# Will this change to a Trainium2 kernel pass its check?

The kernel runs 3 model parts in a row (sana, mpt1b, qwenmoe) on the 8 cores of one Trainium2 chip. It is written with Tile and Bass and kept as a source tree under src/, which a build step joins into one file. The check builds it, runs it in the instruction-level simulator with the race detector on, and compares the outputs with a reference. The source before the change passes.

## The change

~~~diff
--- a/src/mpt1b/order.py
+++ b/src/mpt1b/order.py
@@ -2,10 +2,10 @@
 from src.common.kit import ACT, BF16, F32, P
 from src.mpt1b import config as cfg, down, output, project, qkv, scores, up, values
 HALF = range(0, 8), range(8, 16)
-def run(kit, shared, first_output, fill, next_load, later):
+def run(kit, shared, first_output, next_load, later):
     live = kit.live
     with kit.exchange.block("mpt", [*buffers(kit), *shared], 17):
-        attention(kit, first_output[0], fill, next_load)
+        attention(kit, first_output[0], next_load)
         products(kit, first_output[1], later)
 def buffers(kit):
     live, mem = kit.live, kit.mem
@@ -17,7 +17,7 @@
     live |= {"x1_m": {}, "ln2_m": {}, "hid_m": {}, "hidT_m": {}, "part_m": {}, "y1_own": {}}
     tiles = mix, *live["h2_m"], *live["stat_m"].values(), *live["recv_m"].values()
     return [*(x[:] for x in tiles), live["y1"][:, :]]
-def attention(kit, first_output, fill, next_load):
+def attention(kit, first_output, next_load):
     live = kit.live
     evac.load_table(kit, ACT.Exp)
     scores.biases(kit)
@@ -40,21 +40,18 @@
     project.product(kit, 1)
     evac.load_table(kit, ACT.Gelu_apprx_tanh)
     project.statistics(kit, 0)
-    fill(kit, range(0, 2))
     project.normalize(kit, 0)
     project.product(kit, 2)
     project.statistics(kit, 1)
-    fill(kit, range(2, 5))
     project.normalize(kit, 1)
     next_load(kit, live["turned"])
-    fill(kit, range(5, 8))
     up.product(kit, 0, 0)
     project.statistics(kit, 2)
     project.normalize(kit, 2)
     up.product(kit, 0, 1)
 def products(kit, first_output, later):
     live = kit.live
-    weights, rows_in, turn_rows, next_qkv, next_sums, load, next_turn, next_scores, next_values, next_project, next_residual, next_finish = later
+    weights, rows_in, turn_keys, turn_rows, next_qkv, next_sums, load, next_turn, next_scores, next_values, next_project, next_residual, next_finish = later
     up.turn(kit, 0, 0)
     up.product(kit, 1, 0)
     first_output(kit, up.turn(kit, 0, 1))
@@ -67,6 +64,7 @@
     output.send_tokens(kit)
     down.product(kit, 1, range(2, 4))
     rows_in(kit)
+    turn_keys(kit, range(0, 8))
     up.product(kit, 2, 0)
     turn_rows(kit)
     up.product(kit, 2, 1)
--- a/src/qwenmoe/plan.py
+++ b/src/qwenmoe/plan.py
@@ -1,6 +1,6 @@
 SPANS = {
     "wqkv_q": ("outer", 0, 24576, 1), "diag_q": ("outer", 24576, 2048, 1), "brow_q": ("outer", 26624, 1536, 1), "turn_q": ("outer", 28160, 256, 1),
-    "v_q": ("proj", 0, 8192, 2), "kT_q": ("acts", 36864, 16448, 1), "k_q": ("early", 0, 8192, 2), "wo_q": ("up", 0, 8192, 1),
+    "v_q": ("proj", 0, 8192, 2), "kT_q": ("acts", 36864, 16448, 1), "k_q": ("proj", 0, 8192, 2), "wo_q": ("up", 0, 8192, 1),
     "parts_q": ("turn", 4032, 4096, 1), "x_q": ("turn", 8128, 4096, 1),
     "pick": ("const", 1504, 32, 1), "mixT_q": ("const", 1600, 64, 1), "vT_q": ("const", 1664, 128, 1), "new_q": ("const", 1792, 128, 1), "gather": ("const", 1920, 64, 1),
     "h_q": ("proj", 24576, 4096, 1), "qkv_part": ("proj", 24576, 1536, 1), "part_q": ("proj", 24576, 4096, 1),
--- a/src/schedule.py
+++ b/src/schedule.py
@@ -9,15 +9,17 @@
     columns = sana.first_half(kit, mpt_loads.attention, small_vectors)
     sana.products(kit, columns, mpt_rows.begin(kit), (mpt_rows.statistics, mpt_rows.normalize))
     mpt_loads.projection(kit, kit.live["turned"])
-    qwen_loads.cached(kit, "k")
     mpt_loads.mlp_up(kit)
     shared = rows_in.begin(kit) + sana_output.begin(kit)
-    later = (qwen_weights, rows_in.normalize, rows_in.turn, qkv.product, qkv.add_up, qwen_loads.output, qkv.turn,
+    later = (qwen_loads.projections, rows_in.normalize, cache.turn_keys, rows_in.turn, qkv.product, qkv.add_up, last_weights, qkv.turn,
              scores.run, values.run, project.run, project.residual, project.finish)
-    mpt.run(kit, shared, (sana_output.send, sana_output.store), cache.turn_keys, mpt_loads.mlp_down, later)
-def qwen_weights(kit, after):
-    qwen_loads.projections(kit, after)
+    mpt.run(kit, shared, (sana_output.send, sana_output.store), down_and_keys, later)
+def down_and_keys(kit, after):
+    mpt_loads.mlp_down(kit, after)
+    qwen_loads.cached(kit, "k")
+def last_weights(kit):
     qwen_loads.cached(kit, "v")
+    qwen_loads.output(kit)
 def small_vectors(kit):
     return vectors.columns(kit, mpt_loads.columns(kit.ins) + qwen_loads.columns(kit.ins)), mpt_loads.slopes(kit)
 
~~~

## Review

The diff moves the k_q tile from region "early" to region "proj", where v_q also stands, and moves the load of K and the turning of keys to later points. This read opens src/mpt1b/order.py, the file of the first hunks. In which order do the loads, rows_in, turn_rows and next_values stand in products before the change?

~~~text
$ cat -n src/mpt1b/order.py | sed -n '20,99p'
20	def attention(kit, first_output, fill, next_load):
21	    live = kit.live
22	    evac.load_table(kit, ACT.Exp)
23	    scores.biases(kit)
24	    qkv.product(kit, 0)
25	    first_output(kit)
26	    qkv.turn(kit, 0)
27	    qkv.product(kit, 1, HALF[0])
28	    scores.rows(kit, 0)
29	    qkv.product(kit, 1, HALF[1])
30	    qkv.turn(kit, 1)
31	    values.mix(kit, 0)
32	    qkv.product(kit, 2, HALF[0])
33	    scores.rows(kit, 1)
34	    qkv.product(kit, 2, HALF[1])
35	    values.mix(kit, 1)
36	    qkv.turn(kit, 2)
37	    scores.rows(kit, 2)
38	    project.product(kit, 0)
39	    values.mix(kit, 2)
40	    project.product(kit, 1)
41	    evac.load_table(kit, ACT.Gelu_apprx_tanh)
42	    project.statistics(kit, 0)
43	    fill(kit, range(0, 2))
44	    project.normalize(kit, 0)
45	    project.product(kit, 2)
46	    project.statistics(kit, 1)
47	    fill(kit, range(2, 5))
48	    project.normalize(kit, 1)
49	    next_load(kit, live["turned"])
50	    fill(kit, range(5, 8))
51	    up.product(kit, 0, 0)
52	    project.statistics(kit, 2)
53	    project.normalize(kit, 2)
54	    up.product(kit, 0, 1)
55	def products(kit, first_output, later):
56	    live = kit.live
57	    weights, rows_in, turn_rows, next_qkv, next_sums, load, next_turn, next_scores, next_values, next_project, next_residual, next_finish = later
58	    up.turn(kit, 0, 0)
59	    up.product(kit, 1, 0)
60	    first_output(kit, up.turn(kit, 0, 1))
61	    down.product(kit, 0, range(4))
62	    up.product(kit, 1, 1)
63	    up.turn(kit, 1, 0)
64	    up.turn(kit, 1, 1)
65	    down.product(kit, 1, range(0, 2))
66	    weights(kit, down.finish(kit, 0))
67	    output.send_tokens(kit)
68	    down.product(kit, 1, range(2, 4))
69	    rows_in(kit)
70	    up.product(kit, 2, 0)
71	    turn_rows(kit)
72	    up.product(kit, 2, 1)
73	    next_qkv(kit)
74	    load(kit)
75	    up.turn(kit, 2, 0)
76	    down.finish(kit, 1)
77	    up.turn(kit, 2, 1)
78	    next_sums(kit)
79	    down.product(kit, 2, range(0, 2))
80	    next_turn(kit)
81	    next_scores(kit)
82	    down.product(kit, 2, range(2, 4))
83	    output.send(kit, (0, 1))
84	    next_values(kit)
85	    next_project(kit)
86	    next_residual(kit)
87	    down.finish(kit, 2)
88	    output.send(kit, (2,))
89	    next_finish(kit)
~~~

In the old products, weights stands at line 66, rows_in at 69, turn_rows at 71, load at 74, next_values at 84. With the change, K loads inside next_load at line 49 and V at line 74. This read opens src/qwenmoe/plan.py, the second file of the diff. What else do its SPANS put in "proj", "acts" and "early", and what frees or places them?

~~~text
$ cat -n src/qwenmoe/plan.py | sed -n '1,50p'
1	SPANS = {
2	    "wqkv_q": ("outer", 0, 24576, 1), "diag_q": ("outer", 24576, 2048, 1), "brow_q": ("outer", 26624, 1536, 1), "turn_q": ("outer", 28160, 256, 1),
3	    "v_q": ("proj", 0, 8192, 2), "kT_q": ("acts", 36864, 16448, 1), "k_q": ("early", 0, 8192, 2), "wo_q": ("up", 0, 8192, 1),
4	    "parts_q": ("turn", 4032, 4096, 1), "x_q": ("turn", 8128, 4096, 1),
5	    "pick": ("const", 1504, 32, 1), "mixT_q": ("const", 1600, 64, 1), "vT_q": ("const", 1664, 128, 1), "new_q": ("const", 1792, 128, 1), "gather": ("const", 1920, 64, 1),
6	    "h_q": ("proj", 24576, 4096, 1), "qkv_part": ("proj", 24576, 1536, 1), "part_q": ("proj", 24576, 4096, 1),
7	    "y2_q": ("proj", 28672, 4096, 1), "turn_b": ("proj", 28672, 1024, 1), "hT_q": ("acts", 53312, 1024, 1),
8	    "qe_q": ("acts", 53312, 514, 1), "qp_q": ("acts", 53888, 514, 1), "vrow_q": ("acts", 54432, 512, 1), "turned_q": ("acts", 54944, 1024, 1),
9	    "turn_a": ("acts", 55968, 1024, 1), "own_q": ("acts", 56992, 256, 1), "pT_q": ("acts", 57248, 512, 1),
10	}
~~~

SPANS places v_q at proj offset 0, 8192, 2, the span the change gives k_q too. None of the ten lines shows what frees or places them. This read opens src/qwenmoe/loads.py, following qwen_loads.cached in the src/schedule.py hunk. On which queue do K and V load, into how many tiles, and with what wait?

~~~text
$ cat -n src/qwenmoe/loads.py | sed -n '1,50p'
1	from src.common.kit import BF16, P
2	from src.qwenmoe import config as cfg
3	def columns(ins):
4	    return [("g_a_q", ins["qwenmoe_g_a"], cfg.STEPS)]
5	def projections(kit, after):
6	    live, mem, ins = kit.live, kit.mem, kit.ins
7	    live["wqkv_q"] = w = mem.place("wqkv_q", [P, 3, cfg.STEPS, cfg.OWN], BF16)
8	    live["brow_q"] = b = mem.place("brow_q", [1, 3 * cfg.OWN], BF16)
9	    live["turn_q"] = t = mem.place("turn_q", [cfg.SEQS, 2, 64], BF16)
10	    n = cfg.OWN
11	    kit.stream.load(w, [(w[:, j], ins[f"qwenmoe_w_{x}"].rearrange("(p t) n -> p t n", p=P)) for j, x in enumerate("qkv")], after=after)
12	    kit.stream.load(b, [], [(b[:, j * n:(j + 1) * n], ins[f"qwenmoe_b_{x}"][None, :]) for j, x in enumerate("qkv")])
13	    kit.stream.load(t, [], [(t[:, j, :], ins[f"qwenmoe_{x}"][:, :].to_broadcast([cfg.SEQS, 64])) for j, x in enumerate(("cos", "sin"))])
14	    live["diag_q"] = d = mem.place("diag_q", [P, cfg.PAIRS, cfg.PAIRS], BF16)
15	    kit.nc.gpsimd.memset(d[:], 0.0)
16	    live["hT_q"] = hT = mem.place("hT_q", [P, cfg.STEPS, cfg.LANE], BF16)
17	    kit.nc.gpsimd.memset(hT[:], 0.0)
18	def cached(kit, name):
19	    live, src = kit.live, kit.ins[f"qwenmoe_{name}_past"]
20	    live[f"{name}_q"] = {}
21	    for h in range(cfg.HEADS):
22	        tile = kit.mem.place(f"{name}_q", [P, cfg.SEQS, 2, P], BF16)
23	        kit.stream.load(tile, [(tile[:].rearrange("p b t e -> p b (t e)"), src[:, h].rearrange("b (p t) e -> p b (t e)", t=2))])
24	        live[f"{name}_q"] |= {h * cfg.SEQS + b: tile[:, b] for b in range(cfg.SEQS)}
25	def output(kit):
26	    live, mem = kit.live, kit.mem
27	    live["wo_q"] = wo = mem.place("wo_q", [P, cfg.HEADS, cfg.WIDTH], BF16)
28	    kit.stream.load(wo, [(wo[:], kit.ins["qwenmoe_w_o"].rearrange("(h p) n -> p h n", p=P))])
~~~

The ten lines of src/qwenmoe/plan.py did not show what frees or places the spans. This read opens src/qwenmoe/cache.py, following cache.turn_keys in the src/schedule.py hunk. Which tiles does turn_keys read and write, on which engines, and does it release k_q at its end?

~~~text
$ cat -n src/qwenmoe/cache.py | sed -n '1,40p'
1	from src.common import evac, transpose
2	from src.common.kit import BF16, P
3	from src.qwenmoe import config as cfg
4	def turn_keys(kit, groups):
5	    if groups[0] == 0:
6	        kit.live["kT_q"] = kit.mem.place("kT_q", [P, cfg.PAIRS, cfg.PAST + 1], BF16)
7	    keys, kT = kit.live["k_q"], kit.live["kT_q"]
8	    for g in groups:
9	        bank = transpose.blocks(kit, [keys[j][:, t, :] for j in range(4 * g, 4 * g + 4) for t in (0, 1)], "keys")
10	        evac.copy(kit, kT[:, 4 * g:4 * g + 4, 0:cfg.PAST].rearrange("p j (t s) -> p j t s", t=2),
11	                  bank[:].rearrange("p (j t) s -> p j t s", t=2), "act" if g % 2 else "dve")
~~~

Lines 18-24 of src/qwenmoe/loads.py place one tile per head and load it through kit.stream with no after. Lines 4-11 of src/qwenmoe/cache.py transpose k_q into kT_q by a bank and release nothing. Which lines of src define place, the regions and the stream's load, and which spans name "proj", "acts" or "early"?

~~~text
$ grep -rnE 'def place|class |def load\b|def load\(|def stream|add_dep|"proj"|"acts"|"early"|release|def region' src
src/mpt1b/plan.py:2:    "wqkv_m": ("proj", 0, 24576, 1), "wo_m": ("proj", 24576, 8192, 1), "wdn_m": ("early", 0, 8192, 4), "wup_m": ("up", 0, 8192, 4),
src/mpt1b/plan.py:8:    "hT_m": ("early", 18432, 12288, 1), "mixall_m": ("acts", 0, 12288, 1), "h2all_m": ("acts", 12288, 4096, 3), "alibi": ("acts", 55296, 3072, 1),
src/mpt1b/plan.py:9:    "hid_m": ("acts", 0, 1024, 4), "hidT_m": ("acts", 4096, 1024, 6), "part_m": ("proj", 16384, 4096, 2), "recv_m": ("acts", 24576, 4096, 3),
src/qwenmoe/plan.py:3:    "v_q": ("proj", 0, 8192, 2), "kT_q": ("acts", 36864, 16448, 1), "k_q": ("early", 0, 8192, 2), "wo_q": ("up", 0, 8192, 1),
src/qwenmoe/plan.py:6:    "h_q": ("proj", 24576, 4096, 1), "qkv_part": ("proj", 24576, 1536, 1), "part_q": ("proj", 24576, 4096, 1),
src/qwenmoe/plan.py:7:    "y2_q": ("proj", 28672, 4096, 1), "turn_b": ("proj", 28672, 1024, 1), "hT_q": ("acts", 53312, 1024, 1),
src/qwenmoe/plan.py:8:    "qe_q": ("acts", 53312, 514, 1), "qp_q": ("acts", 53888, 514, 1), "vrow_q": ("acts", 54432, 512, 1), "turned_q": ("acts", 54944, 1024, 1),
src/qwenmoe/plan.py:9:    "turn_a": ("acts", 55968, 1024, 1), "own_q": ("acts", 56992, 256, 1), "pT_q": ("acts", 57248, 512, 1),
src/sana/plan.py:3:    "wkv_s": ("early", 0, 6912, 3), "wq_s": ("early", 20736, 3456, 3), "h2all_s": ("acts", 0, 18432, 1),
src/sana/plan.py:4:    "x_s": ("acts", 0, 4480, 4), "mixall_s": ("up", 0, 18432, 1),
src/sana/plan.py:5:    "hT_s": ("acts", 18432, 18432, 1), "hidall_s": ("acts", 18432, 18432, 1),
src/sana/plan.py:6:    "k_s": ("acts", 36864, 2304, 1), "v_s": ("acts", 39168, 2304, 1), "xres_s": ("acts", 41472, 2240, 1), "bo_s": ("acts", 43712, 576, 1),
src/sana/plan.py:7:    "state_s": ("acts", 44288, 832, 1), "q_s": ("acts", 45120, 576, 3), "qT_s": ("acts", 46848, 768, 3), "mixed_s": ("acts", 49152, 576, 3),
src/common/kit.py:11:class Kit:
src/common/arena.py:8:    ("proj", 32896),
src/common/arena.py:10:    ("early", 32768),
src/common/arena.py:11:    ("acts", 58368),
src/common/arena.py:31:class Arena:
src/common/arena.py:45:    def place(self, name, shape, dtype):
src/common/stream.py:4:class Stream:
src/common/stream.py:11:    def load(self, tile, pairs, pool=(), queue=None, after=None, short=False):
src/common/exchange.py:9:class Exchange:
src/common/pipeline.py:3:class Pipeline:
src/build.py:43:class Module:
src/build.py:112:            self.edit(n.lineno, line.index(n.name.encode(), line.index(b"class " if isinstance(n, ast.ClassDef) else b"def ", n.col_offset) + 4), n.name, self.prefix + n.name)
src/build.py:158:def load(name):
src/build.py:181:    def place(name):
~~~

The grep pointed to place at line 45 of src/common/arena.py and put wdn_m at early 0, 8192, 4 and wqkv_m at proj 0, 24576, 1. This read opens src/common/arena.py. When a new tile falls on bytes of an older one, what does place release, and how are the 2 slots of k_q and of v_q treated?

~~~text
$ cat -n src/common/arena.py | sed -n '1,75p'
1	from concourse import mybir
2	BYTES = {mybir.dt.float32: 4, mybir.dt.bfloat16: 2, mybir.dt.int32: 4}
3	TOTAL = 212858
4	SIZES = (
5	    ("const", 2048),
6	    ("small", 2048),
7	    ("outer", 30336),
8	    ("proj", 32896),
9	    ("up", 32768),
10	    ("early", 32768),
11	    ("acts", 58368),
12	    ("rows", 8128),
13	    ("turn", 12736),
14	)
15	COMMON = {
16	    "ident": ("const", 0, 256, 1), "mask": ("const", 256, 256, 1), "ones": ("const", 512, 256, 1), "rows": ("const", 768, 256, 1),
17	    "block_cols": ("const", 1024, 160, 1), "cols": ("const", 1184, 160, 1), "cols_raw": ("small", 1600, 96, 1), "spare": ("const", 1408, 4, 1), "power": ("const", 1376, 4, 1),
18	    "stats": ("small", 1696, 128, 2), "mv": ("small", 256, 32, 4), "rstd": ("small", 384, 32, 4), "spread": ("small", 512, 32, 4),
19	    "stat_own": ("small", 640, 32, 4), "stat_all": ("rows", 6784, 192, 7),
20	    "soft_top": ("small", 1344, 32, 2), "soft_sum": ("small", 1408, 32, 2), "soft_inv": ("small", 1472, 32, 2), "soft_kept": ("small", 1536, 32, 2),
21	    "x1": ("rows", 0, 1120, 4), "y0": ("rows", 4480, 576, 4),
22	    "turned": ("turn", 0, 768, 3), "normal": ("turn", 2304, 576, 3),
23	}
24	BANK = 2048
25	BANKS = {
26	    "k": (0, 2), "v": (2, 2), "q": (0, 2), "nd": (2, 2),
27	    "mm": (0, 4), "tr": (4, 4),
28	    "ab": (0, 2), "c": (2, 1), "pv": (3, 1), "s": (4, 2), "tr2": (6, 2),
29	    "mm4": (0, 4), "one": (4, 2), "keys": (6, 2),
30	}
31	class Arena:
32	    def __init__(self, ctx, tc, *plans):
33	        first, at = {}, 0
34	        for name, size in SIZES:
35	            first[name], at = at, at + size
36	        assert at <= TOTAL, at
37	        limit = dict(SIZES)
38	        self.spans = {}
39	        for plan in (COMMON, *plans):
40	            for name, (region, offset, size, slots) in plan.items():
41	                assert name not in self.spans and offset + (-(-size // 32) * 32) * slots <= limit[region], name
42	                self.spans[name] = (first[region] + offset, size, slots)
43	        self.pool = ctx.enter_context(tc.sbuf_pool(name="arena", bufs=1))
44	        self.psum = ctx.enter_context(tc.psum_pool(name="banks", bufs=1))
45	    def place(self, name, shape, dtype):
46	        at, size, slots = self.spans[name]
47	        need = BYTES[dtype]
48	        for n in shape[1:]:
49	            need *= n
50	        assert need <= size, (name, need, size)
51	        return self.pool.tile(list(shape), dtype, name=name, tag=name, offset=at, bufs=slots)
52	    def bank(self, kind, shape, dtype=mybir.dt.float32):
53	        first, slots = BANKS[kind]
54	        whole = self.psum.tile([128, BANK // BYTES[dtype]], dtype, name=kind, tag=kind, offset=first * BANK, bufs=slots)
55	        return shaped(whole, shape)
56	def shaped(whole, shape):
57	    n = 1
58	    for x in shape[1:]:
59	        n *= x
60	    part = whole[:shape[0], 0:n]
61	    return part if len(shape) == 2 else part.rearrange("p (a b) -> p a b", b=shape[2])
~~~

Lines 45-51 of src/common/arena.py pass offset and bufs to pool.tile and show no release; k_q and v_q each ask for 8192 times 2 bytes at proj 0. This read opens src/common/stream.py, named by kit.stream.load in src/qwenmoe/loads.py. Which queue do the loads share, what does after wait on, and can V's load block one behind it?

~~~text
$ cat -n src/common/stream.py | sed -n '1,60p'
1	from src.common import order
2	RING, POOL_RING = 14, 6
3	SHORT = 1024
4	class Stream:
5	    def __init__(self, tc):
6	        self.tc, self.nc, self.turn, self.pool_turn = tc, tc.nc, 0, 0
7	        self.ring = [tc.alloc_semaphore(f"stream{i}") for i in range(RING)]
8	        self.pool_ring = [tc.alloc_semaphore(f"pool_stream{i}") for i in range(POOL_RING)]
9	    def store(self, dst, src):
10	        return self.nc.sync.dma_start(out=dst, in_=src, max_dma_last_dim=SHORT)
11	    def load(self, tile, pairs, pool=(), queue=None, after=None, short=False):
12	        if short:
13	            pairs = [(dst[:, s], src[:, s]) for dst, src in pairs for s in range(dst.shape[1])]
14	        done = {}
15	        if pairs:
16	            sem = self.ring[self.turn % RING]
17	            self.turn += 1
18	            done[sem, 16 * len(pairs)] = [tile]
19	        if pool:
20	            pool_sem = self.pool_ring[self.pool_turn % POOL_RING]
21	            self.pool_turn += 1
22	            done[pool_sem, 16 * len(pool)] = [tile]
23	        with self.tc.tile_critical(name="load", done=done):
24	            if after is not None:
25	                order.behind(self.tc, None, after)
26	            for dst, src in pairs:
27	                more = {"max_dma_last_dim": SHORT} if short else {}
28	                (queue or self.nc.sync).dma_start(out=dst, in_=src, **more).then_inc(sem, 16)
29	            for dst, src in pool:
30	                with self.nc.allow_non_contiguous_dma("vectors of a few hundred values"):
31	                    self.nc.gpsimd.dma_start(out=dst, in_=src).then_inc(pool_sem, 16)
~~~

The pairs of a load take one of 14 ring semaphores in turn and go to nc.sync unless a queue is given; entries given as pool take one of 6 others and go to nc.gpsimd. The argument after becomes an order.behind inside tile_critical. The change moves loads in the trace, which shifts their places in the ring. Lines 11-28 do not settle whether V blocks a load. Which lines of lib/concourse define done on tile_critical and the tile's offset and overlap release?

~~~text
$ grep -rnE 'def tile_critical|done[:=].*sem|overlap.*(tile|slot|offset|tag)|offset.*(tag|overlap|release)|reuse.*semaphore|semaphore.*reuse' lib/concourse
(library or docs, not printed)
~~~

The grep pointed to tile_critical at line 849 of lib/concourse/tile_rust.pyi, to an overlap message at line 3614 of tile_autobufs.py, and to a line on offset at 77 of tensor_handle.pyi. This read takes the first. How must a later load that names the same ring semaphore in done be ordered behind the earlier one?

~~~text
$ cat -n lib/concourse/tile_rust.pyi | sed -n '849,915p'
(library or docs, not printed)
~~~

Lines 849-855 of lib/concourse/tile_rust.pyi give only the signature of done; the ring's reuse stays undecided. The acts lines printed for src/mpt1b/plan.py end at 36864, save alibi at 55296; kT_q spans 36864 to 53312. Which src lines open the banks that "keys" shares, read k_q, kT_q and v_q, or call stream.load?

~~~text
$ grep -rnE '\.bank\(|\.blocks\(|"(k|v|kT)_q"\]|stream\.load\(' src
src/mpt1b/down.py:12:        return mem.bank("mm4", [P, 512]), steps, engine, lambda bank: evac.copy(kit, part[:, at], bank, engine)
src/mpt1b/down.py:18:    bank = mem.bank("one", [P, cfg.OWN])
src/mpt1b/values.py:7:    out = mem.bank("pv", [P, cfg.HEADS, P])
src/mpt1b/values.py:10:        turned = transpose.blocks(kit, [p[:, b * P:(b + 1) * P] for b in range(i + 1)], "tr2")
src/mpt1b/project.py:6:    bank = mem.bank("one", [P, cfg.OWN])
src/mpt1b/up.py:10:    kit.pipeline.run([(kit.mem.bank("mm4", [P, 512]), steps, "act", gelu)], [live["h2_m"][i], *live["wup_tiles"]], [hid])
src/mpt1b/up.py:15:    out = transpose.blocks(kit, [hid[:, t::4] for t in range(4)], "tr2")
src/mpt1b/scores.py:18:        bank = mem.bank("s", [P, n])
src/mpt1b/loads.py:12:    kit.stream.load(w, [(w[:, j].rearrange("p (c j) n -> p c (j n)", j=2), pairs_of(ins[f"mpt1b_w_{x}"])) for j, x in enumerate("qkv")])
src/mpt1b/loads.py:15:    kit.stream.load(wo, [(wo[:], steps_of(kit.ins["mpt1b_w_o"]))], after=after)
src/mpt1b/loads.py:21:        kit.stream.load(up, [(up[:].rearrange("p (c j) n -> p c (j n)", j=2), src[:, c:c + 2, :])], short=True)
src/mpt1b/loads.py:29:        kit.stream.load(down, [(down[:], src[:, s // 4, s % 4:s % 4 + 2, :])], after=after if s == 0 else None)
src/mpt1b/loads.py:34:    kit.stream.load(raw, [], [(raw[:], kit.ins["mpt1b_slope"][None, :].to_broadcast([P, cfg.HEADS]))])
src/mpt1b/qkv.py:9:        live["ab_m"][i] = mem.bank("ab", [P, 2 * N]), mem.bank("c", [P, N])
src/mpt1b/qkv.py:21:    bank = transpose.blocks(kit, [live["qk_m"][i][:, b * P:(b + 1) * P] for b in range(4)], "tr2")
src/qwenmoe/values.py:7:    bank = transpose.blocks(kit, [p[:, t * P:(t + 1) * P] for t in (0, 1)], "tr2")
src/qwenmoe/values.py:12:    both = mem.bank("one", [P, P + n])
src/qwenmoe/values.py:17:        matmul.add_up(nc, mix[:, j:j + 1], [(live["v_q"][j][:, t, :], pT[:, t, at:at + 1]) for t in (0, 1)])
src/qwenmoe/project.py:9:        bank = mem.bank("mm4", [P, 512])
src/qwenmoe/project.py:16:    live["sum_q"] = [kit.mem.bank("mm4", [P, 512])[:cfg.SEQS] for _ in range(4)]
src/qwenmoe/rows_in.py:24:        bank = transpose.blocks(kit, [h[:, s::cfg.STEPS] for s in range(first, first + 8)], "tr2")
src/qwenmoe/cache.py:6:        kit.live["kT_q"] = kit.mem.place("kT_q", [P, cfg.PAIRS, cfg.PAST + 1], BF16)
src/qwenmoe/cache.py:7:    keys, kT = kit.live["k_q"], kit.live["kT_q"]
src/qwenmoe/cache.py:9:        bank = transpose.blocks(kit, [keys[j][:, t, :] for j in range(4 * g, 4 * g + 4) for t in (0, 1)], "keys")
src/qwenmoe/scores.py:7:    s = kit.mem.bank("one", [P, cfg.PAST + 1])
src/qwenmoe/scores.py:11:            kit.nc.tensor.matmul(s[lane(g), :], lhsT=live["diag_q"][:, j, :], rhs=live["kT_q"][:, j, :], start=m == 0, stop=m == cfg.EACH - 1)
src/qwenmoe/loads.py:11:    kit.stream.load(w, [(w[:, j], ins[f"qwenmoe_w_{x}"].rearrange("(p t) n -> p t n", p=P)) for j, x in enumerate("qkv")], after=after)
src/qwenmoe/loads.py:12:    kit.stream.load(b, [], [(b[:, j * n:(j + 1) * n], ins[f"qwenmoe_b_{x}"][None, :]) for j, x in enumerate("qkv")])
src/qwenmoe/loads.py:13:    kit.stream.load(t, [], [(t[:, j, :], ins[f"qwenmoe_{x}"][:, :].to_broadcast([cfg.SEQS, 64])) for j, x in enumerate(("cos", "sin"))])
src/qwenmoe/loads.py:23:        kit.stream.load(tile, [(tile[:].rearrange("p b t e -> p b (t e)"), src[:, h].rearrange("b (p t) e -> p b (t e)", t=2))])
src/qwenmoe/loads.py:28:    kit.stream.load(wo, [(wo[:], kit.ins["qwenmoe_w_o"].rearrange("(h p) n -> p h n", p=P))])
src/qwenmoe/qkv.py:9:    qk, v = mem.bank("mm4", [P, 2 * n]), mem.bank("mm4", [P, n])
src/qwenmoe/qkv.py:21:    qk, v = mem.bank("mm4", [P, 2 * n])[:b], mem.bank("mm4", [P, n])[:b]
src/qwenmoe/qkv.py:43:    bank = transpose.blocks(kit, blocks, "tr2")
src/qwenmoe/qkv.py:49:    evac.copy(kit, pairs(live["kT_q"][:, :, cfg.PAST]), bank[:, 2:4, 0:b], "act")
src/sana/states.py:8:        bank = mem.bank("tr", [P, P + 1])
src/sana/mix.py:6:    bank = mem.bank("nd", [P, 3, cfg.WIDE])
src/sana/queries.py:6:    bank = mem.bank("q", [P, cfg.WIN])
src/sana/queries.py:13:    bank = transpose.blocks(kit, [live["q"][i][:, at:at + n] for at, n in cfg.BLOCKS])
src/sana/shares.py:19:    kit.stream.load(raw, [], pairs)
(56 lines in all)
~~~

Of 56 lines 40 were printed: src/qwenmoe/cache.py:7 reads k_q, values.py:17 reads v_q, scores.py:11 reads kT_q, and src/mpt1b/loads.py:15, 21 and 29 load on the ring. The ring's reuse and bank overlap stay undecided. What do the docs say of done semaphores used again, and of tiles given overlapping offsets?

~~~text
$ grep -rnE 'done=|done map|`done`|offset=|overlapping (offset|tile|byte|range|span)|share (the )?(bytes|address|a bank)|used again|tile_critical' docs
(library or docs, not printed)
~~~

The grep pointed to lines 48 and 147 of docs/trainium-docs/programming-models/02-tile.md: tiles with offsets may overlap, the part on a tile's first write is cut off in the grep's line, and the values in done= count from the section's entry. This last read takes lines 118 to 160 there, for the ring of src/common/stream.py. What must hold when a section adds to a semaphore an earlier section used?

~~~text
$ cat -n docs/trainium-docs/programming-models/02-tile.md | sed -n '118,160p'
(library or docs, not printed)
~~~

Line 147 of 02-tile.md says that the values in done= count from the section's entry, and line 157 that increments on a listed semaphore are held back until the section before has completed its count. This is taken to close the ring's reuse. Left open: the bodies of rows_in.normalize, the exchange and transpose.blocks, and the sizes in config were not read. Does the changed kernel build, run without a race and match the reference?

## Verdict

1. K moves from early 0 to proj 0 (8192 x 2) and loads after mlp_down at order.py:49. One turn_keys over groups 0 to 7 follows rows_in at line 69. V moves from line 66 to line 74, before wo_q.
2. Proj: wqkv_m ends at 24576, part_m starts at 16384, and k_q and v_q end at 16384. The qkv products at lines 24-34 are traced before K's load; turn_keys is traced before V's. Arena.place uses offset=, and 02-tile.md:48 says that Tile adds the waits.
3. Acts: kT_q takes 36864 to 53312. The printed acts spans there are Sana's; mpt's recv_m ends at 36864, alibi starts at 55296 and hT_q at 53312. Column PAST (qkv.py:49) and the scores follow turn_keys.
4. Ring: K takes other semaphores of the 14 in stream.py. By 02-tile.md:157 increments on a semaphore listed in done= are held back until the section before has completed its count.
5. Queue, the heaviest risk: on sync, V waits for turn_keys, which needs K. K is ahead of V, and nothing in the order read makes turn_keys need a load behind V, so no cycle appears.
6. Banks: "keys" and "tr2" share (6, 2). up.py:15 and rows_in.py:24 place theirs through transpose.blocks, likely emptied at once. The bodies of transpose.blocks, rows_in.normalize and the exchange were not read, so this stays open, weighed as small.

Forecast: passes.

## The check

~~~text
tile_stack_sana_mpt1b_qwenmoe.py: 50 modules, 1271 lines
Relative error of output 0 in the simulator: 2.831e-03
Relative error of output 1 in the simulator: 4.243e-03
Relative error of output 2 in the simulator: 5.263e-03
1 passed
~~~

## What the pass rests on

The run passed: output errors are 2.831e-03, 4.243e-03 and 5.263e-03. K and V share proj 0, and K is ahead of V in trace order, which is the candidate for a break. Line 48 of 02-tile.md, found by the earlier grep, was cut. Does a later tile on shared bytes wait for reads of the older tile that are traced after it?

~~~text
$ cat -n docs/trainium-docs/programming-models/02-tile.md | sed -n '46,90p'
(library or docs, not printed)
~~~

Line 48 of 02-tile.md makes no exception for reads traced later: where tiles placed with offset= overlap, the first write of a tile comes after the last use of the tiles that were written before it on the same bytes. If V were written first, K's load would wait for the V read at values.py:17. This read opens src/qwenmoe/values.py. Does that read depend on the scores, and so on kT_q?

~~~text
$ cat -n src/qwenmoe/values.py | sed -n '1,30p'
1	from src.common import evac, matmul, transpose
2	from src.common.kit import ALU, BF16, F32, P
3	from src.qwenmoe import config as cfg
4	def run(kit):
5	    live, mem, nc = kit.live, kit.mem, kit.nc
6	    n, (p, new) = cfg.PAIRS, live["p_q"]
7	    bank = transpose.blocks(kit, [p[:, t * P:(t + 1) * P] for t in (0, 1)], "tr2")
8	    pT = mem.place("pT_q", [P, 2, P], BF16)
9	    evac.copy(kit, pT[:], bank[:], "act")
10	    own = mem.place("own_q", [P, P], BF16)
11	    nc.vector.tensor_scalar(own[:], live["ident"][:], new, None, op0=ALU.mult)
12	    both = mem.bank("one", [P, P + n])
13	    spread, mix = both[:, 0:P], both[:, P:]
14	    nc.tensor.matmul(spread, lhsT=live["ones"][:], rhs=own[:], start=True, stop=True)
15	    for j in range(n):
16	        at = cfg.LANE * (j // cfg.EACH) + j % cfg.EACH
17	        matmul.add_up(nc, mix[:, j:j + 1], [(live["v_q"][j][:, t, :], pT[:, t, at:at + 1]) for t in (0, 1)])
18	    lanes = lambda ap, width: ap.rearrange("p (g m) -> p g m", g=cfg.GROUPS)[:, :, 0:width]
19	    part = mem.place("new_q", [P, n], F32)
20	    nc.vector.tensor_tensor(lanes(part[:], cfg.EACH), lanes(live["vT_q"][:], cfg.EACH), lanes(spread, cfg.EACH), op=ALU.mult)
21	    live["mixT_q"] = mixT = mem.place("mixT_q", [P, n], BF16)
22	    nc.vector.tensor_tensor(mixT[:], mix, part[:], op=ALU.add)
~~~

Lines 6-9 of src/qwenmoe/values.py fill pT from p_q, and line 17 multiplies it with v_q; where p_q is made is not shown there. This read opens src/qwenmoe/scores.py, whose line 11 reads kT_q by the earlier grep. Where do the probabilities that values.py turns come from, and do they need the whole of kT_q?

~~~text
$ cat -n src/qwenmoe/scores.py | sed -n '1,40p'
1	from src.common import softmax
2	from src.common.kit import P
3	from src.qwenmoe import config as cfg
4	from src.qwenmoe.qkv import lane
5	def run(kit):
6	    live = kit.live
7	    s = kit.mem.bank("one", [P, cfg.PAST + 1])
8	    for m in range(cfg.EACH):
9	        for g in range(cfg.GROUPS):
10	            j = cfg.EACH * g + m
11	            kit.nc.tensor.matmul(s[lane(g), :], lhsT=live["diag_q"][:, j, :], rhs=live["kT_q"][:, j, :], start=m == 0, stop=m == cfg.EACH - 1)
12	    live["p_q"] = softmax.rows(kit, s[:], P, ("qe_q", "qp_q"), cfg.SCALE, keep=cfg.PAST)
~~~

Lines 6-17 of src/qwenmoe/values.py read p_q into pT_q and multiply with v_q, and scores.py:7-12 makes p_q from kT_q, which cache.py:9-11 fills from k_q. So the last use of V depends on K. Does the kernel still build when V is written on proj 0 ahead of K?

The change puts K and V on the same 16384 bytes of proj, so it rests on the order that K is written and turned before V is written. The patch loads V just ahead of K in down_and_keys. By the rule for offsets K's first write then waits for V's last use, at values.py:17. That use needs p_q, p_q needs kT_q, and kT_q needs K. The circle has no start, so Tile's scheduler should report a deadlock at the build, before any core runs.

~~~diff
--- a/src/schedule.py
+++ b/src/schedule.py
@@ -16,9 +16,9 @@
     mpt.run(kit, shared, (sana_output.send, sana_output.store), down_and_keys, later)
 def down_and_keys(kit, after):
     mpt_loads.mlp_down(kit, after)
+    qwen_loads.cached(kit, "v")
     qwen_loads.cached(kit, "k")
 def last_weights(kit):
-    qwen_loads.cached(kit, "v")
     qwen_loads.output(kit)
 def small_vectors(kit):
     return vectors.columns(kit, mpt_loads.columns(kit.ins) + qwen_loads.columns(kit.ins)), mpt_loads.slopes(kit)
~~~

The build stops with a deadlock from Tile's scheduler: the load of k_q waits for the release of v_q, whose last reader in values.run depends on the keys turned from k_q. No output is compared.

~~~text
tile_stack_sana_mpt1b_qwenmoe.py: 50 modules, 1271 lines
E   concourse.bass_interp.DeadlockException: Deadlock detected!
E   Tile k_q_2884 (needed by I-4592, InstRemoteWaitInc from src/common/stream.py:23) is waiting for a slot of tag 'k_q' (without tag= or offset=, a tile's tag is its name) of pool 'arena' (bufs=2); live tiles on the bytes of that tag's free slots: v_q_2874, v_q_2879.
E   If tiles on the same bytes must be live at the same time, give one of them other bytes, for example with offset= or a larger ring window.
Core 0 deadlocked waiting for tile slot k_q_2884 (space=SB, bytes=1048576, tag=Some("k_q_arena_95")) in I-4592
(cores stuck: [0]; every core's waits and its program are in check.log)
1 failed
~~~

## Why

In src/qwenmoe/plan.py the change puts k_q on proj 0, the bytes of v_q. By 02-tile.md, where SBUF or PSUM tiles placed with offset= overlap, Tile holds a tile's first write until those already written there have been used for the last time. V's load in last_weights thus waits for turn_keys in src/qwenmoe/cache.py, which reads k_q and nothing of V, and the changed kernel passed. With V loaded first, the build deadlocked: k_q waited for a slot while both v_q tiles were live, and V's read in values.py needs scores made from K. The runs do not separate this need from the traced order of turn_keys and values.run. Carry away: sharing bytes held where the earlier-written tile's last use needed nothing from the later tile, and deadlocked where it did.

Read before the verdict: src/mpt1b/order.py:20-99, src/qwenmoe/plan.py:1-50, src/qwenmoe/loads.py:1-50, src/qwenmoe/cache.py:1-40, src/common/arena.py:1-75, src/common/stream.py:1-60, lib/concourse/tile_rust.pyi:849-915, docs/trainium-docs/programming-models/02-tile.md:118-160.
